# Will this change to a Trainium2 kernel pass its check?

The kernel runs 3 model parts in a row (ditl, mixerb, mamba370) on the 8 cores of one Trainium2 chip. It is written with Tile and Bass and kept as a source tree under src/, which a build step joins into one file. The check builds it, runs it in the instruction-level simulator with the race detector on, and compares the outputs with a reference. The source before the change passes.

## The change

~~~diff
--- a/src/ditl/norm2.py
+++ b/src/ditl/norm2.py
@@ -4,12 +4,16 @@
 def statistics(k, c, half, bs):
     g = lambda n: getattr(k.t, n + str(half))
     ownernorm.stats(k, c, g("nss")[:], g("nvar")[:], g("nrs")[:], k.t.blk4[:].rearrange("p q b -> p (q b)"), bs)
-def emit(k, c, half, bs, bt):
-    t, p = k.t, k.pe
+def scaled(k, c, half, bs):
+    t = k.t
     g = lambda n: getattr(t, n + str(half))
     k.dve.wait_ge(*c.rows_norm)
     ownernorm.scaled(k, c, g("x1")[:], g("nrs")[:], t.mrows[:, SCALE2, :], t.mrows[:, SHIFT2, :], g("h2c")[:], g("h2n")[:], bs)
-    p.wait_ge(k.DVE, c.dve)
+    c.h2n = c.dve
+def leave(k, c, half, bt):
+    t, p = k.t, k.pe
+    g = lambda n: getattr(t, n + str(half))
+    p.wait_ge(k.DVE, c.h2n)
     p.wait_ge(*c.bank[bt])
     for f in range(2):
         mm = p.transpose(bf16(k, bt)[:, f * 128:f * 128 + 128], g("h2n")[:, f * 128:f * 128 + 128], t.id[:])
--- a/src/mixerb/token_mix.py
+++ b/src/mixerb/token_mix.py
@@ -4,7 +4,7 @@
 from src.mixerb import config as cfg
 UP_AT = (1, 2, 3)
 PARTS = ((0, 512), (512, 256))
-def emit(k, c, b, x, x_arrival, x_first):
+def emit(k, c, b, x, x_arrival, x_first, between=None):
     t, p, p0, a0 = k.t, k.pe, c.pe, c.act
     wtu, wtd = getattr(t, f"wtu{b}"), getattr(t, f"wtd{b}")
     tile = lambda a, i: a[:].rearrange("p (q i) c -> p i q c", i=2)[:, i]
@@ -39,6 +39,10 @@
         residual()
     p.wait_ge(getattr(k.X, f"th{b}"), exchange.ARRIVED)
     up(0), up(1), up(2)
+    extra = int(between is not None)
+    if between:
+        c.pe = p0 + 3
+        between(k, c)
     if not x_first:
         residual()
     down(0), down(1), down(2)
@@ -47,8 +51,8 @@
         k.act.wait_ge(k.PE, p0 + UP_AT[j])
         col = cfg.PER_BLOCK * b + cfg.BTU + j
         k.act.activation(t.tg[:, j, :], wide(k, 2 * (j % 2), 768), ACT.Gelu_apprx_tanh, bias=t.vcolM[:, col:col + 1]).then_inc(k.ACT, 1)
-    c.pe, c.act = p0 + 7, a0 + 3
-    c.acc = p0 + 6
+    c.pe, c.act = p0 + 7 + extra, a0 + 3
+    c.acc = p0 + 6 + extra
     c.bank[0] = c.bank[1] = (k.ACT, a0 + 3)
     c.bank[2] = c.bank[3] = (k.ACT, a0 + 2)
 
--- a/src/schedule.py
+++ b/src/schedule.py
@@ -104,7 +104,8 @@
     mod.along_rows(k, c, mod.SCALE2, 6)
     c.rows_norm = (k.ACT, c.act)
     norm2.statistics(k, c, 1, 2)
-    norm2.emit(k, c, 1, 2, 5)
+    norm2.scaled(k, c, 1, 2)
+    norm2.leave(k, c, 1, 5)
     attention.prepare(k, c, 0)
     oproj.own_rows(k, c, 0, 5)
     oproj.prepare(k, c, 0, 5, c.pe, c.rows1)
@@ -133,18 +134,18 @@
             mfold.bias(k, c, 0, 5)
             mfold.gain(k, c, 0)
             oproj.owner(k, c, 0, 6)
-            norm2.statistics(k, c, 0, 2)
-            norm2.emit(k, c, 0, 2, 7)
-            finish.prepare(k, c, 0)
-            mfold.token_rows(k, c, 1, 5)
+            warm.spin(k, c, 6, 2)
         else:
             mlp.down(k, c, 0, 0, c.hid0, (2, 3))
             mfold.bias(k, c, 1, 5)
             mfold.gain(k, c, 1)
-        token_mix.emit(k, c, b, full, arrival, x_first=b == 1)
+        token_mix.emit(k, c, b, full, arrival, b == 1, None if b else half0_norm)
         if b == 1:
             exchange.await_credits(k, "rows")
-        warm.spin(k, c, 7, 2)
+        if b == 0:
+            norm2.leave(k, c, 0, 2)
+            mfold.token_rows(k, c, 1, 3)
+        warm.spin(k, c, 3 + 4 * b, 2)
         channel_norm.emit(k, c, b)
         warm.spin(k, c, 2, 2)
         channel_mlp.emit(k, c, b)
@@ -155,6 +156,7 @@
             mlp.down(k, c, 0, 1, c.hid0, (4, 5))
             bfold.vectors(k, c, 2)
             bfold.diagonals(k, c)
+            warm.spin(k, c, 4, 2)
         channel_mlp.owner(k, c, b, 3)
         if b == 0:
             k.pool.wait_ge(k.PE, c.pe)
@@ -164,6 +166,10 @@
         if b == 0:
             channel_mlp.send(k, c, b, full)
     return x
+def half0_norm(k, c):
+    norm2.statistics(k, c, 0, 0)
+    norm2.scaled(k, c, 0, 0)
+    finish.prepare(k, c, 0)
 def while_norm_travels(k, c):
     channel_mlp.send(k, c, 1, k.t.y1f)
 def filler(k, c):
~~~

## Review

The change moves the half-0 statistics and scaled into token_mix block 0 and shifts banks and the PE count. Which banks do up and down use, and where does each PE, ACT and DVE count step in token_mix?

~~~text
$ cat -n src/mixerb/token_mix.py | sed -n '1,70p'
1	from src.common import exchange
2	from src.common.kit import ACT, wide
3	from src.common.stream import wait
4	from src.mixerb import config as cfg
5	UP_AT = (1, 2, 3)
6	PARTS = ((0, 512), (512, 256))
7	def emit(k, c, b, x, x_arrival, x_first):
8	    t, p, p0, a0 = k.t, k.pe, c.pe, c.act
9	    wtu, wtd = getattr(t, f"wtu{b}"), getattr(t, f"wtd{b}")
10	    tile = lambda a, i: a[:].rearrange("p (q i) c -> p i q c", i=2)[:, i]
11	    acc = lambda i, c0, n: wide(k, 4 + 2 * i, 768)[:, c0:c0 + n]
12	    def up(j):
13	        if j < 2:
14	            p.wait_ge(*c.bank[2 * j])
15	            p.wait_ge(*c.bank[2 * j + 1])
16	        else:
17	            p.wait_ge(k.ACT, a0 + 1)
18	        for i in range(2):
19	            for c0, n in PARTS:
20	                q = c0 // 256
21	                mm = p.matmul(wide(k, 2 * (j % 2), 768)[:, c0:c0 + n], lhsT=wtu[:, i, j * 128:j * 128 + 128], rhs=tile(t.hA, i)[:, q:q + n // 256, :], start=i == 0, stop=i == 1)
22	        mm.then_inc(k.PE, 1)
23	    def down(j):
24	        p.wait_ge(k.ACT, a0 + 1 + j)
25	        for i in range(2):
26	            for c0, n in PARTS:
27	                mm = p.matmul(acc(i, c0, n), lhsT=wtd[:, j, i * 128:i * 128 + 128], rhs=t.tg[:, j, c0:c0 + n], start=False, stop=j == 2)
28	            if j == 2 or i == 1:
29	                mm.then_inc(k.PE, 1)
30	    def residual():
31	        p.wait_ge(x_arrival, exchange.ARRIVED)
32	        for i in range(2):
33	            for c0, n in PARTS:
34	                q = c0 // 256
35	                p.wait_ge(*c.bank[4 + 2 * i + (c0 > 0)])
36	                p.matmul(acc(i, c0, n), lhsT=t.id[:], rhs=tile(x, i)[:, q:q + n // 256, :], start=True, stop=False)
37	    wait(k, p, cfg.l_tok(b))
38	    if x_first:
39	        residual()
40	    p.wait_ge(getattr(k.X, f"th{b}"), exchange.ARRIVED)
41	    up(0), up(1), up(2)
42	    if not x_first:
43	        residual()
44	    down(0), down(1), down(2)
45	    k.act.wait_ge(k.DVE, c.vcolM)
46	    for j in range(3):
47	        k.act.wait_ge(k.PE, p0 + UP_AT[j])
48	        col = cfg.PER_BLOCK * b + cfg.BTU + j
49	        k.act.activation(t.tg[:, j, :], wide(k, 2 * (j % 2), 768), ACT.Gelu_apprx_tanh, bias=t.vcolM[:, col:col + 1]).then_inc(k.ACT, 1)
50	    c.pe, c.act = p0 + 7, a0 + 3
51	    c.acc = p0 + 6
52	    c.bank[0] = c.bank[1] = (k.ACT, a0 + 3)
53	    c.bank[2] = c.bank[3] = (k.ACT, a0 + 2)
~~~

The difference splits norm2.emit into scaled and leave, and keeps the tail of the old function. What do the remaining lines of norm2.py do with banks, counts and sends?

~~~text
$ cat -n src/ditl/norm2.py | sed -n '1,50p'
1	from src.common import exchange, ownernorm
2	from src.common.kit import bf16
3	from src.ditl.modulation import SCALE2, SHIFT2
4	def statistics(k, c, half, bs):
5	    g = lambda n: getattr(k.t, n + str(half))
6	    ownernorm.stats(k, c, g("nss")[:], g("nvar")[:], g("nrs")[:], k.t.blk4[:].rearrange("p q b -> p (q b)"), bs)
7	def emit(k, c, half, bs, bt):
8	    t, p = k.t, k.pe
9	    g = lambda n: getattr(t, n + str(half))
10	    k.dve.wait_ge(*c.rows_norm)
11	    ownernorm.scaled(k, c, g("x1")[:], g("nrs")[:], t.mrows[:, SCALE2, :], t.mrows[:, SHIFT2, :], g("h2c")[:], g("h2n")[:], bs)
12	    p.wait_ge(k.DVE, c.dve)
13	    p.wait_ge(*c.bank[bt])
14	    for f in range(2):
15	        mm = p.transpose(bf16(k, bt)[:, f * 128:f * 128 + 128], g("h2n")[:, f * 128:f * 128 + 128], t.id[:])
16	    mm.then_inc(k.PE, 1)
17	    c.pe += 1
18	    k.act.wait_ge(k.PE, c.pe)
19	    k.act.copy(g("h2T")[:].rearrange("p (q f) s -> p f q s", f=2), bf16(k, bt, 256).rearrange("p (f q s) -> p f q s", f=2, q=4)).then_inc(k.ACT, 1)
20	    c.act += 1
21	    c.bank[bt] = (k.ACT, c.act)
22	    k.pool.wait_ge(k.ACT, c.act)
23	    exchange.gather_slots(k, c, g("h2")[:], g("h2T")[:].rearrange("p j s -> p (j s)"), f"h2{half}")
~~~

The reads showed up(0) and up(2) both writing wide(k, 0, 768), c.bank[0] set again at line 52 after the loop, and the new statistics placed on bank 0 between up(2) and the gelu loop. Hazards: bank 0 shared with up(2), the counts of PE, ACT and DVE, engine order, and bank 3 of later work. What are the lines of ownernorm?

~~~text
$ grep -rnE . src/common/ownernorm.py
1:from src.common.kit import ACT, ALU, f32
2:def squares(k, c, x, sums, scratch):
3:    k.act.wait_ge(k.DVE, c.dve)
4:    k.act.activation(scratch, x, ACT.Square, accum_out=sums[:, 1:2]).then_inc(k.ACT, 1)
5:    k.pool.wait_ge(k.DVE, c.dve)
6:    k.pool.tensor_scalar(sums[:, 2:3], sums[:, 0:1], -1.0, None, ALU.mult).then_inc(k.POOL, 1)
7:    c.act, c.pool = c.act + 1, c.pool + 1
8:    c.squared = (c.act, c.pool)
9:def stats(k, c, sums, var, rs, fold, bank):
10:    n, p = sums.shape[0], k.pe
11:    ps = f32(k, bank, 3, n)
12:    p.wait_ge(*c.bank[bank])
13:    p.matmul(ps, lhsT=k.t.epsr[:, 0:n], rhs=k.t.epsr[:, 128:131], start=True, stop=False)
14:    p.wait_ge(k.ACT, c.squared[0])
15:    p.wait_ge(k.POOL, c.squared[1])
16:    p.matmul(ps, lhsT=fold, rhs=sums, start=False, stop=True).then_inc(k.PE, 1)
17:    k.dve.wait_ge(k.PE, c.pe + 1)
18:    k.dve.tensor_scalar(var, ps[:, 2:3], ps[:, 0:1], ps[:, 1:2], ALU.mult, ALU.add).then_inc(k.DVE, 1)
19:    k.dve.wait_ge(k.DVE, c.dve + 1)
20:    k.dve.tensor_scalar(var, var, 1e-6, None, ALU.max).then_inc(k.DVE, 1)
21:    k.pool.wait_ge(k.DVE, c.dve + 2)
22:    k.pool.tensor_tensor(rs, var, k.t.mhalf[:n, 0:1], ALU.pow).then_inc(k.POOL, 1)
23:    c.dve, c.pe, c.pool = c.dve + 2, c.pe + 1, c.pool + 1
24:    c.rs[bank] = c.pool
25:def scaled(k, c, x, rs, gain, shift, mid, out, bank):
26:    v, d0, n = k.dve, c.dve, x.shape[0]
27:    v.scalar_tensor_tensor(mid, x, f32(k, bank, 1, n), gain, ALU.subtract, ALU.mult).then_inc(k.DVE, 1)
28:    v.wait_ge(k.DVE, d0 + 1)
29:    v.wait_ge(k.POOL, c.rs[bank])
30:    v.scalar_tensor_tensor(out, mid, rs, shift, ALU.mult, ALU.add).then_inc(k.DVE, 1)
31:    c.dve = d0 + 2
32:    c.bank[bank] = (k.DVE, d0 + 1)
~~~

Lines 11 and 21 of token_mix.py name wide from kit for bank spans, and norm2.py names bf16. Which bytes of PSUM do wide, bf16 and the other bank helpers address in kit?

~~~text
$ grep -rnE . src/common/kit.py
1:from types import SimpleNamespace
2:from concourse import mybir
3:F32, BF16 = mybir.dt.float32, mybir.dt.bfloat16
4:ALU, ACT, AX = mybir.AluOpType, mybir.ActivationFunctionType, mybir.AxisListType
5:HALVES = (1, 0)
6:def open_kit(tc, ins, t, banks, arrivals, gates, credits):
7:    nc = tc.nc
8:    k = SimpleNamespace(tc=tc, nc=nc, ins=ins, t=t, banks=banks, pe=nc.tensor, act=nc.scalar, dve=nc.vector, pool=nc.gpsimd, sp=nc.sync)
9:    for n in ("PE", "ACT", "DVE", "POOL"):
10:        setattr(k, n, tc.alloc_semaphore("count_" + n.lower()))
11:    k.X = SimpleNamespace(**{n: tc.alloc_semaphore("x_" + n, fresh=True) for n in arrivals})
12:    k.L = SimpleNamespace(**{n: tc.alloc_semaphore("l_" + n) for n in gates})
13:    k.C = SimpleNamespace(**{n: tc.alloc_semaphore("c_" + n, fresh=True) for n in credits})
14:    k.D = SimpleNamespace(**{n: tc.alloc_semaphore("d_" + n) for n in credits})
15:    return k
16:def start_counts(k):
17:    return SimpleNamespace(pe=0, act=0, dve=0, pool=0, sent=0, bank=[(k.PE, 0)] * 8, rs=[0] * 8)
18:def f32(k, b, n=512, p=128):
19:    return k.banks[:p, b, :n]
20:def bf16(k, b, n=1024, p=128):
21:    return k.banks[:p, b, :].bitcast(BF16)[:, :n]
22:def wide(k, b, n):
23:    return k.banks[:, b:b + 2, :].rearrange("p b c -> p (b c)")[:, :n]
~~~

The new hook calls finish.prepare between up(2) and residual, while the old code called it ahead of token_mix. What does finish.prepare issue, on which engines, and which counts does it step?

~~~text
$ grep -rnE . src/ditl/finish.py
1:from src.common import exchange, ownersum
2:from src.common.kit import ALU, f32
3:from src.ditl.modulation import GATE2, GATE2_BIAS
4:def prepare(k, c, half):
5:    t, v = k.t, k.dve
6:    v.wait_ge(k.DVE, c.dve)
7:    v.wait_ge(*c.rows2)
8:    v.tensor_tensor(getattr(t, f"xb2{half}")[:], getattr(t, f"x1{half}")[:], t.mrows[:, GATE2_BIAS, :], ALU.add).then_inc(k.DVE, 1)
9:    c.dve = c.xb2 = c.dve + 1
10:def emit(k, c, half, bank):
11:    t, v, d0 = k.t, k.dve, c.dve
12:    g = lambda n: getattr(t, n + str(half))
13:    ownersum.emit(k, c, g("recv"), [getattr(k.X, f"rs{half}{s}") for s in "ab"], exchange.ARRIVED, 4, bank)
14:    v.wait_ge(k.PE, c.pe)
15:    v.tensor_tensor(g("x2")[:], f32(k, bank, 256), t.mrows[:, GATE2, :], ALU.mult).then_inc(k.DVE, 1)
16:    v.wait_ge(k.DVE, d0 + 1)
17:    v.scalar_tensor_tensor(g("y0")[:], g("x2")[:], 1.0, g("xb2")[:], ALU.mult, ALU.add, accum_out=g("yss")[:, 0:1]).then_inc(k.DVE, 1)
18:    c.dve = c.y0[half] = d0 + 2
19:    c.bank[bank] = (k.DVE, d0 + 1)
20:def send(k, c, half):
21:    k.pool.wait_ge(k.DVE, c.y0[half])
22:    exchange.spread_rows(k, c, getattr(k.t, f"y0f{half}")[:], getattr(k.t, f"y0{half}")[:], f"y0{half}")
~~~

ownernorm.py line 11 puts the three statistics columns at bank 0, which wide(k, 0, 768) of up(2) covers too, and line 12 waits for c.bank[0]. The change moves mfold.token_rows for block 1 from bank 5 before token_mix to bank 3 after norm2.leave. Where are mfold's token_rows and the uses of c.bank[0], c.bank[2], c.squared or c.vcolM?

~~~text
$ grep -rnE 'c\.squared|c\.vcolM|def token_rows|c\.bank\[0|c\.bank\[2|import.*mfold|c\.bank = ' src
src/ditl/attention.py:63:    c.bank[0:4] = [(k.ACT, a0 + 1 + u) for u in range(4)]
src/mixerb/channel_mlp.py:52:            c.bank[0], c.bank[1] = (k.ACT, c.chT[0][0]), (k.DVE, c.chT[0][1])
src/mixerb/channel_mlp.py:53:            c.bank[2], c.bank[3] = (k.ACT, a0 + 4), (k.DVE, d0 + 1)
src/mixerb/fold.py:16:    c.vcolM = d0 + 3
src/mixerb/fold.py:18:def token_rows(k, c, b, bank):
src/mixerb/fold.py:35:    p.wait_ge(k.DVE, c.vcolM)
src/mixerb/channel_norm.py:46:        p.wait_ge(*c.bank[2 * i + half])
src/mixerb/token_mix.py:14:            p.wait_ge(*c.bank[2 * j])
src/mixerb/token_mix.py:15:            p.wait_ge(*c.bank[2 * j + 1])
src/mixerb/token_mix.py:45:    k.act.wait_ge(k.DVE, c.vcolM)
src/mixerb/token_mix.py:52:    c.bank[0] = c.bank[1] = (k.ACT, a0 + 3)
src/mixerb/token_mix.py:53:    c.bank[2] = c.bank[3] = (k.ACT, a0 + 2)
src/schedule.py:6:from src.mixerb import channel_mlp, channel_norm, config as mcfg, fold as mfold, token_mix, token_norm
src/common/ownernorm.py:8:    c.squared = (c.act, c.pool)
src/common/ownernorm.py:14:    p.wait_ge(k.ACT, c.squared[0])
src/common/ownernorm.py:15:    p.wait_ge(k.POOL, c.squared[1])
src/mamba370/decay.py:17:    p.wait_ge(*c.bank[0])
src/mamba370/decay.py:25:    c.bank[0] = (k.DVE, c.dve)
src/mamba370/decay.py:63:    p.wait_ge(*c.bank[0])
src/mamba370/decay.py:75:    c.bank[0] = (k.DVE, c.dve)
~~~

kit.py lines 18 to 23 index one banks tensor by bank number. Where are the banks and nss0 allocated, and under which Tile construct do the instructions run?

~~~text
$ grep -rnE 'banks|nss|blk4|tile_critical|critical|h2T|h2n|h2c|epsr' src
src/ditl/norm2.py:6:    ownernorm.stats(k, c, g("nss")[:], g("nvar")[:], g("nrs")[:], k.t.blk4[:].rearrange("p q b -> p (q b)"), bs)
src/ditl/norm2.py:11:    ownernorm.scaled(k, c, g("x1")[:], g("nrs")[:], t.mrows[:, SCALE2, :], t.mrows[:, SHIFT2, :], g("h2c")[:], g("h2n")[:], bs)
src/ditl/norm2.py:15:        mm = p.transpose(bf16(k, bt)[:, f * 128:f * 128 + 128], g("h2n")[:, f * 128:f * 128 + 128], t.id[:])
src/ditl/norm2.py:19:    k.act.copy(g("h2T")[:].rearrange("p (q f) s -> p f q s", f=2), bf16(k, bt, 256).rearrange("p (f q s) -> p f q s", f=2, q=4)).then_inc(k.ACT, 1)
src/ditl/norm2.py:23:    exchange.gather_slots(k, c, g("h2")[:], g("h2T")[:].rearrange("p j s -> p (j s)"), f"h2{half}")
src/ditl/mlp.py:5:def up(k, c, half, banks):
src/ditl/mlp.py:11:        b = banks[m % 2]
src/ditl/mlp.py:21:    c.bank[banks[0]], c.bank[banks[1]] = (k.ACT, a0 + 3), (k.ACT, a0 + 4)
src/ditl/mlp.py:22:def down(k, c, half, i, hid, banks):
src/ditl/mlp.py:26:    for b in banks:
src/ditl/mlp.py:30:        for n, b in enumerate(banks):
src/ditl/mlp.py:35:    k.act.copy(g("part")[:, i, 0:512], f32(k, banks[0])).then_inc(k.ACT, 1)
src/ditl/mlp.py:37:    k.dve.tensor_copy(g("part")[:, i, 512:1024], f32(k, banks[1])).then_inc(k.DVE, 1)
src/ditl/mlp.py:39:    c.bank[banks[0]], c.bank[banks[1]] = (k.ACT, c.act), (k.DVE, c.dve)
src/ditl/plan.py:20:        ("xb", [128, 256], F32), ("x1", [128, 256], F32), ("xb2", [128, 256], F32), ("nss", [128, 3], F32), ("nsq", [128, 256], BF16),
src/ditl/plan.py:21:        ("nvar", [128, 1], F32), ("nrs", [128, 1], F32), ("h2c", [128, 256], F32), ("h2n", [128, 256], BF16), ("h2T", [128, 8, 32], BF16),
src/ditl/modulation.py:76:                    mm = k.pe.matmul(k.banks[32 * q:32 * q + 32, bank, at:at + 128], lhsT=col.to_broadcast([128, 32]), rhs=t.id[:], start=term == 0, stop=term == 1)
src/ditl/oproj.py:15:            mm = p.matmul(k.banks[32 * q:32 * q + 32, bank, :256], lhsT=t.pick[:, 16 - 16 * i:48 - 16 * i], rhs=t.x[:, 2 * half + i, q * 256:q * 256 + 256], start=i == 0, stop=i == 1)
src/ditl/oproj.py:25:def project(k, c, half, i, bt, banks):
src/ditl/oproj.py:35:    for n, b in enumerate(banks):
src/ditl/oproj.py:39:    k.act.copy(g("opart")[:, i, 0:512], f32(k, banks[0])).then_inc(k.ACT, 1)
src/ditl/oproj.py:41:    k.dve.tensor_copy(g("opart")[:, i, 512:1024], f32(k, banks[1])).then_inc(k.DVE, 1)
src/ditl/oproj.py:43:    c.bank[bt], c.bank[banks[0]], c.bank[banks[1]] = (k.ACT, a0 + 1), (k.ACT, a0 + 2), (k.DVE, c.dve)
src/ditl/oproj.py:54:    v.scalar_tensor_tensor(g("x1")[:], g("x1")[:], 1.0, g("xb")[:], ALU.mult, ALU.add, accum_out=g("nss")[:, 0:1]).then_inc(k.DVE, 1)
src/ditl/oproj.py:57:    ownernorm.squares(k, c, g("x1")[:], g("nss"), g("nsq")[:])
src/main.py:23:    with arena.open_arena(nc, memory.REGIONS) as (t, banks):
src/main.py:24:        k = kit.open_kit(tc, ins, t, banks, schedule.ARRIVALS, schedule.GATES, schedule.CREDITS)
src/main.py:27:        with tc.tile_critical(name="layers", done=done):
src/mixerb/fold.py:24:            mm = p.matmul(k.banks[32 * q:32 * q + 32, bank, n * 256:n * 256 + 256], lhsT=t.ones[0:1, 0:32], rhs=t.trow[:, 2 * b + n, q * 256:q * 256 + 256], start=True, stop=True)
src/schedule.py:51:    done[(k.end, 1)] = [getattr(t, n)[:] for n in vars(t) if n not in stored] + [k.banks[:]]
src/common/ownersum.py:5:    out = lambda q: k.banks[32 * q:32 * q + 32, bank, :256]
src/common/kit.py:6:def open_kit(tc, ins, t, banks, arrivals, gates, credits):
src/common/kit.py:8:    k = SimpleNamespace(tc=tc, nc=nc, ins=ins, t=t, banks=banks, pe=nc.tensor, act=nc.scalar, dve=nc.vector, pool=nc.gpsimd, sp=nc.sync)
src/common/kit.py:19:    return k.banks[:p, b, :n]
src/common/kit.py:21:    return k.banks[:p, b, :].bitcast(BF16)[:, :n]
src/common/kit.py:23:    return k.banks[:, b:b + 2, :].rearrange("p b c -> p (b c)")[:, :n]
src/common/arena.py:24:    with nc.sbuf_tensor("arena", [128, LIMIT - ORIGIN - 64], mybir.dt.uint8) as _, nc.psum_tensor("banks", [128, 8, 512], F32) as banks:
src/common/arena.py:28:        yield t, banks
src/common/setup.py:5:    ("blk3", [128, 3, 32], F32), ("blk4", [128, 4, 32], F32), ("blkr", [128, 3, 32], F32), ("mhalf", [128, 4], F32),
src/common/setup.py:6:    ("zero", [128, 128], F32), ("mask32", [128, 128], F32), ("mask", [128, 128], BF16), ("junk", [128, 4], F32), ("heard", [128, 8, 4], F32), ("epsr", [1, 132], F32),
(52 lines in all)
~~~

The greps showed that fold.py holds the functions, that arena.py line 24 makes banks one raw PSUM tensor, and that main.py line 27 runs the layers in tile_critical. What do bias, gain and token_rows write, and where do they wait?

~~~text
$ cat -n src/mixerb/fold.py | sed -n '1,60p'
1	from src.common.kit import ALU, bf16, f32
2	from src.common.stream import wait
3	from src.mixerb import config as cfg
4	def columns(k, c, bank):
5	    t, d0 = k.t, c.dve
6	    wait(k, k.pe, cfg.L_VEC)
7	    k.pe.wait_ge(*c.bank[bank])
8	    k.pe.transpose(bf16(k, bank, 40), t.vrowM[:], t.id[:40, :40]).then_inc(k.PE, 1)
9	    k.dve.wait_ge(k.PE, c.pe + 1)
10	    k.dve.tensor_copy(t.vcolM[:], bf16(k, bank, 40)).then_inc(k.DVE, 1)
11	    k.dve.wait_ge(k.DVE, d0 + 1)
12	    for b in cfg.BLOCKS:
13	        at = cfg.PER_BLOCK * b + cfg.BC
14	        k.dve.tensor_copy(getattr(t, f"bcb{b}")[:], t.vcolM[:, at:at + 6]).then_inc(k.DVE, 1)
15	    c.pe, c.dve = c.pe + 1, d0 + 3
16	    c.vcolM = d0 + 3
17	    c.bank[bank] = (k.DVE, d0 + 1)
18	def token_rows(k, c, b, bank):
19	    t, p = k.t, k.pe
20	    wait(k, p, cfg.L_VEC)
21	    p.wait_ge(*c.bank[bank])
22	    for n in range(2):
23	        for q in range(3):
24	            mm = p.matmul(k.banks[32 * q:32 * q + 32, bank, n * 256:n * 256 + 256], lhsT=t.ones[0:1, 0:32], rhs=t.trow[:, 2 * b + n, q * 256:q * 256 + 256], start=True, stop=True)
25	    mm.then_inc(k.PE, 1)
26	    c.pe += 1
27	    k.act.wait_ge(k.PE, c.pe)
28	    k.act.copy(t.tgb[:, 2 * b:2 * b + 2, :].rearrange("p n c -> p (n c)"), f32(k, bank, 512, 96)).then_inc(k.ACT, 1)
29	    c.act = c.tgb = c.act + 1
30	    c.bank[bank] = (k.ACT, c.act)
31	def bias(k, c, b, bank):
32	    t, p, v = k.t, k.pe, k.dve
33	    w, bcb, col = getattr(t, f"wcu{b}"), getattr(t, f"bcb{b}"), cfg.PER_BLOCK * b
34	    wait(k, p, cfg.l_up(b))
35	    p.wait_ge(k.DVE, c.vcolM)
36	    p.wait_ge(*c.bank[bank])
37	    for m in range(3):
38	        for kk in range(6):
39	            mm = p.matmul(f32(k, bank)[:, m:m + 1], lhsT=w[:, kk, m * 128:m * 128 + 128], rhs=bcb[:, kk:kk + 1], start=kk == 0, stop=kk == 5)
40	    mm.then_inc(k.PE, 1)
41	    c.pe = c.raw = c.pe + 1
42	    v.wait_ge(k.PE, c.pe)
43	    v.tensor_tensor(getattr(t, f"bupf{b}")[:], f32(k, bank, 3), t.vcolM[:, col + cfg.BUP:col + cfg.BUP + 3], ALU.add).then_inc(k.DVE, 1)
44	    c.dve += 1
45	    c.bank[bank] = (k.DVE, c.dve)
46	def gain(k, c, b):
47	    t, v = k.t, k.dve
48	    w, col = getattr(t, f"wcu{b}"), cfg.PER_BLOCK * b + cfg.GC
49	    v.wait_ge(k.PE, c.raw)
50	    for kk in range(6):
51	        v.tensor_scalar(w[:, kk, :], w[:, kk, :], t.vcolM[:, col + kk:col + kk + 1], None, ALU.mult).then_inc(k.DVE, 1)
52	    c.dve += 6
53	    c.wcu[b] = c.dve
~~~

The statistics of half 0 wait for c.squared, which ownernorm.squares sets. The visible lines of oproj.py showed only part of owner. What do lines 44 to 57 do?

~~~text
$ cat -n src/ditl/oproj.py | sed -n '40,57p'
40	    k.dve.wait_ge(k.PE, p0 + 3)
41	    k.dve.tensor_copy(g("opart")[:, i, 512:1024], f32(k, banks[1])).then_inc(k.DVE, 1)
42	    c.pe, c.act, c.dve = p0 + 3, a0 + 2, c.dve + 1
43	    c.bank[bt], c.bank[banks[0]], c.bank[banks[1]] = (k.ACT, a0 + 1), (k.ACT, a0 + 2), (k.DVE, c.dve)
44	    k.pool.wait_ge(k.ACT, c.act)
45	    k.pool.wait_ge(k.DVE, c.dve)
46	    exchange.scatter_tile(k, c, g("orecv")[:, i, :], g("opart")[:, i, :], f"mix{half}{'ab'[i]}")
47	def owner(k, c, half, bank):
48	    t, v, d0 = k.t, k.dve, c.dve
49	    g = lambda n: getattr(t, n + str(half))
50	    ownersum.emit(k, c, g("orecv"), [getattr(k.X, f"mix{half}{s}") for s in "ab"], exchange.ARRIVED, 4, bank)
51	    v.wait_ge(k.PE, c.pe)
52	    v.tensor_tensor(g("x1")[:], f32(k, bank, 256), t.mrows[:, GATE1, :], ALU.mult).then_inc(k.DVE, 1)
53	    v.wait_ge(k.DVE, d0 + 1)
54	    v.scalar_tensor_tensor(g("x1")[:], g("x1")[:], 1.0, g("xb")[:], ALU.mult, ALU.add, accum_out=g("nss")[:, 0:1]).then_inc(k.DVE, 1)
55	    c.dve = d0 + 2
56	    c.bank[bank] = (k.DVE, d0 + 1)
57	    ownernorm.squares(k, c, g("x1")[:], g("nss"), g("nsq")[:])
~~~

main.py line 27 opens a tile_critical region. Does Tile add waits between instructions inside such a region, or does it leave the order to the author's semaphores?

~~~text
$ grep -rnE tile_critical docs
(library or docs, not printed)
~~~

The grep pointed to 02-tile.md line 118, which says that Tile puts no waits of its own between the instructions of a critical section's body. For bank 0, statistics with bs 0 follow up(2) on PE, with no wait for the third gelu.

## Verdict

1. The change calls half0_norm inside block 0 of token_mix, after up(2) and before residual, with statistics on bank 0 instead of bank 2 ahead of token_mix.
2. Before, kit.py lines 22 to 23 and token_mix.py line 21 gave banks 0 and 1 to up(0) and up(2), and in block 0 only residual, on banks 4 to 7, stood on PE between up(2) and the down steps on the same banks.
3. Now ownernorm.py lines 11 to 16 write columns 0 to 2 of bank 0 right after up(2). Line 12 waits for c.bank[0], which token_mix.py line 52 renews only after the hook, so the entry is from before token_mix. Lines 14 and 15 wait for c.squared, set by oproj.py line 57 before token_mix.
4. The third gelu, token_mix.py lines 47 to 49, waits for p0 + 3, which up(2) gives, and reads bank 0 on ACT. Nothing orders it with the PE write: main.py line 27 is a tile_critical section, and Tile puts no waits of its own between the instructions of its body.
5. Counts close: the statistics give p0 + 4, the down steps 4 more, so p0 + 8 and c.acc p0 + 7 agree with extra.
6. Banks 2 and 3: leave and token_rows wait for c.bank (token_mix.py line 53), and ACT sets it again. No blocking cycle was found: gelus 0 to 2 need no work of the hook.
7. Bank 0 weighs most.

Forecast: data race.

## The check

~~~text
tile_stack_ditl_mixerb_mamba370.py: 39 modules, 1782 lines
E   concourse.bass_interp.WorkerRaceCondition: Worker process crashed during simulation: 1 (exit code 1), 2 (exit code 1), 3 (exit code 1), 4 (exit code 1), 5 (exit code 1), 6 (exit code 1), 7 (exit code 1), 8 (exit code 1)
E   Worker 1 raised bass_rust.PsumBankConflict: PSUM bank conflict (core 0): Activation READ(banks) and the earlier PE WRITE(banks) both use PSUM bank 0, partitions 0-31, and nothing orders them: the earlier instruction is PE instruction #477 and engine Activation is only synchronized with PE instructions through #475. Two engines may not access one 2048-byte PSUM bank within the same 32-partition quadrant at the same time, reads included and whether or not their bytes overlap (here partitions 0-127 on PE and 0-127 on Activation): the bank is one single-ported RAM per partition and the hardware does not arbitrate. On trn2 the NEFF runs to completion and NRT reports TRAINIUM_NC_ERROR_TYPE_PSUM_COLLISION (NRT_EXEC_COMPLETED_WITH_ERR, code 1004), a colliding read can return corrupted data and a colliding Activation or DVE write is mostly dropped; measured for every pairing of a PE write, an Activation read or write and a DVE read or write in one block, clean across quadrants and across banks. Order the two with a semaphore wait, or put them on different banks. (neuron-cc's scheduler fen
E   Prior Instruction I-1358 :  PE Matmult wait:S[count_pool]>=19 out=[dt.float32@banks_set:[[4096, 128], [1, 3]]] in=[dt.float32@timed_kernel/nss0_203_set:[[3, 128], [1, 3]], dt.float32@timed_kernel/blk4_114_set:[[128, 128], [1, 128]]] start_tensor_calc=False stop_tensor_calc=True tile_size=(128, 128) tile_position=(0, 0)  update:S[count_pe]++1 layer=timed_kernel
E   Current Instruction I-1403 : ACT Activation wait:S[count_pe]>=71 out=[dt.bfloat16@timed_kernel/tg_165_set+1536:[[2304, 128], [1, 768]]] in=[dt.float32@banks_set:[[4096, 128], [1, 768]], dt.float32@timed_kernel/vcolM_250_set+2:[[40, 128], [1, 1]], 1, 0] func=ActivationFunctionType.Gelu_apprx_tanh  update:S[count_act]++1 layer=timed_kernel
E   Prior WRITE AP: PhysicalAccessPattern(ap=[[4096, 128], [1, 3]], offset=0, dtype=dt.float32, dynamic_ap_info=None, memref='banks', memsetref='banks_set', shape_register=None, bass_ap=None)
E   Current READ AP: PhysicalAccessPattern(ap=[[4096, 128], [1, 768]], offset=0, dtype=dt.float32, dynamic_ap_info=None, memref='banks', memsetref='banks_set', shape_register=None, bass_ap=None)
E   Prior Instruction Traceback:
E     File "test_sim_stack_ditl_mixerb_mamba370.py", line 1161, in test_tile_stack_ditl_mixerb_mamba370
E       _rtest()
E     File "test_sim_stack_ditl_mixerb_mamba370.py", line 867, in test_tile_stack_ditl_mixerb_mamba370
E       _ret = tile_stack_ditl_mixerb_mamba370_kernel(tc, ins, outs)
E     File "src/main.py:28, in tile_stack_ditl_mixerb_mamba370_kernel
E       done.update(schedule__emit(k))
E     File "src/schedule.py:34, in schedule__emit
E       x = schedule__mixer(k, c)
E     File "src/schedule.py:142, in schedule__mixer
E       mixerb_token_mix__emit(k, c, b, full, arrival, b == 1, None if b else schedule__half0_norm)
E     File "src/mixerb/token_mix.py:45, in mixerb_token_mix__emit
E       between(k, c)
E     File "src/schedule.py:170, in schedule__half0_norm
E       ditl_norm2__statistics(k, c, 0, 0)
E     File "src/ditl/norm2.py:6, in ditl_norm2__statistics
E       common_ownernorm__stats(k, c, g("nss")[:], g("nvar")[:], g("nrs")[:], k.t.blk4[:].rearrange("p q b -> p (q b)"), bs)
E     File "src/common/ownernorm.py:16, in common_ownernorm__stats
E       p.matmul(ps, lhsT=fold, rhs=sums, start=False, stop=True).then_inc(k.PE, 1)
E   Current Instruction Traceback:
E     File "test_sim_stack_ditl_mixerb_mamba370.py", line 1161, in test_tile_stack_ditl_mixerb_mamba370
E       _rtest()
E     File "test_sim_stack_ditl_mixerb_mamba370.py", line 867, in test_tile_stack_ditl_mixerb_mamba370
E       _ret = tile_stack_ditl_mixerb_mamba370_kernel(tc, ins, outs)
E     File "src/main.py:28, in tile_stack_ditl_mixerb_mamba370_kernel
E       done.update(schedule__emit(k))
E     File "src/schedule.py:34, in schedule__emit
E       x = schedule__mixer(k, c)
E     File "src/schedule.py:142, in schedule__mixer
E       mixerb_token_mix__emit(k, c, b, full, arrival, b == 1, None if b else schedule__half0_norm)
E     File "src/mixerb/token_mix.py:53, in mixerb_token_mix__emit
E       k.act.activation(t.tg[:, j, :], common_kit__wide(k, 2 * (j % 2), 768), common_kit__ACT.Gelu_apprx_tanh, bias=t.vcolM[:, col:col + 1]).then_inc(k.ACT, 1)
E   (The other workers' errors are in this exception's `raised`, and on stderr.)
1 failed
~~~

## Finding the cause

The run answered the question: PsumBankConflict between the statistics matmul at ownernorm.py line 16 and the third gelu at token_mix.py line 53, on bank 0. One question stayed open: diag shares bytes with trow, a tensor that token_rows for block 1 now reads later. What writes diag and wo2?

~~~text
$ grep -rnE 'diag|wo2' src
src/schedule.py:158:            bfold.diagonals(k, c)
src/mamba370/config.py:22:        [(t.wo2[:], chunks(g("w_o")))],
src/mamba370/plan.py:8:LATE = [("wo2", [128, 2, 1024], BF16), ("diag", [128, 4, 4, 128], BF16)]
src/mamba370/conv.py:28:    k.pe.wait_ge(k.DVE, c.diag)
src/mamba370/conv.py:30:        mm = k.pe.matmul(f32(k, b, 256), lhsT=k.t.diag[:, ch, j, :], rhs=k.t.uT[:, ch, j:j + 256], start=j == 0, stop=j == 3)
src/mamba370/fold.py:40:def diagonals(k, c):
src/mamba370/fold.py:45:            v.tensor_scalar(t.diag[:, ch, j, :], t.id[:], t.vcolS[:, at:at + 1], None, ALU.mult).then_inc(k.DVE, 1)
src/mamba370/fold.py:46:    c.dve = c.diag = c.dve + 16
src/mamba370/fold.py:58:        v.tensor_scalar(t.wo2[:, kk, :], t.wo2[:, kk, :], t.vcolS[:, cfg.GO + kk:cfg.GO + kk + 1], 0.5, ALU.mult, ALU.mult).then_inc(k.DVE, 1)
src/mamba370/fold.py:59:    c.dve = c.wo2 = d0 + 10
src/mamba370/out.py:11:            mm = p.matmul(f32(k, banks[o]), lhsT=t.yT[:, pr, i * 128:i * 128 + 128], rhs=t.wo2[:, pr, n * 512:n * 512 + 512], start=pr == 0, stop=pr == 1)
~~~

The conflict is with the third gelu, which reads what up(2) wrote, so another bank is wanted for the statistics that residual later orders by its own c.bank waits. In the changed token_mix.py, does residual look c.bank up after the hook has run, and for each bank from 4 to 7?

~~~text
$ cat -n src/mixerb/token_mix.py | sed -n '28,60p'
28	            if j == 2 or i == 1:
29	                mm.then_inc(k.PE, 1)
30	    def residual():
31	        p.wait_ge(x_arrival, exchange.ARRIVED)
32	        for i in range(2):
33	            for c0, n in PARTS:
34	                q = c0 // 256
35	                p.wait_ge(*c.bank[4 + 2 * i + (c0 > 0)])
36	                p.matmul(acc(i, c0, n), lhsT=t.id[:], rhs=tile(x, i)[:, q:q + n // 256, :], start=True, stop=False)
37	    wait(k, p, cfg.l_tok(b))
38	    if x_first:
39	        residual()
40	    p.wait_ge(getattr(k.X, f"th{b}"), exchange.ARRIVED)
41	    up(0), up(1), up(2)
42	    extra = int(between is not None)
43	    if between:
44	        c.pe = p0 + 3
45	        between(k, c)
46	    if not x_first:
47	        residual()
48	    down(0), down(1), down(2)
49	    k.act.wait_ge(k.DVE, c.vcolM)
50	    for j in range(3):
51	        k.act.wait_ge(k.PE, p0 + UP_AT[j])
52	        col = cfg.PER_BLOCK * b + cfg.BTU + j
53	        k.act.activation(t.tg[:, j, :], wide(k, 2 * (j % 2), 768), ACT.Gelu_apprx_tanh, bias=t.vcolM[:, col:col + 1]).then_inc(k.ACT, 1)
54	    c.pe, c.act = p0 + 7 + extra, a0 + 3
55	    c.acc = p0 + 6 + extra
56	    c.bank[0] = c.bank[1] = (k.ACT, a0 + 3)
57	    c.bank[2] = c.bank[3] = (k.ACT, a0 + 2)
~~~

A bank from 4 to 7 must have a c.bank entry that covers its last readers when the hook runs. In the changed src/schedule.py, which calls ahead of the hook use banks 4 to 7, and how is half0_norm written?

~~~text
$ cat -n src/schedule.py | sed -n '118,178p'
118	    hid = c.hid
119	    attention.results(k, c, 0)
120	    mlp.down(k, c, 1, 0, hid, (0, 1))
121	    mlp.down(k, c, 1, 1, hid, (4, 5))
122	    mfold.columns(k, c, 6)
123	    mfold.token_rows(k, c, 0, 2)
124	    oproj.project(k, c, 0, 0, 7, (2, 3))
125	    oproj.project(k, c, 0, 1, 7, (2, 3))
126	    finish.emit(k, c, 1, 1)
127	def mixer(k, c):
128	    t = k.t
129	    x, sums, full, arrival = t.y01[:96, :], t.yss1[:96, :], t.y0f1, k.X.y01
130	    for b in mcfg.BLOCKS:
131	        token_norm.emit(k, c, b, x, sums, 3)
132	        if b == 0:
133	            finish.send(k, c, 1)
134	            mfold.bias(k, c, 0, 5)
135	            mfold.gain(k, c, 0)
136	            oproj.owner(k, c, 0, 6)
137	            warm.spin(k, c, 6, 2)
138	        else:
139	            mlp.down(k, c, 0, 0, c.hid0, (2, 3))
140	            mfold.bias(k, c, 1, 5)
141	            mfold.gain(k, c, 1)
142	        token_mix.emit(k, c, b, full, arrival, b == 1, None if b else half0_norm)
143	        if b == 1:
144	            exchange.await_credits(k, "rows")
145	        if b == 0:
146	            norm2.leave(k, c, 0, 2)
147	            mfold.token_rows(k, c, 1, 3)
148	        warm.spin(k, c, 3 + 4 * b, 2)
149	        channel_norm.emit(k, c, b)
150	        warm.spin(k, c, 2, 2)
151	        channel_mlp.emit(k, c, b)
152	        if b == 0:
153	            mlp.up(k, c, 0, (4, 5))
154	            c.hid0 = c.hid
155	        else:
156	            mlp.down(k, c, 0, 1, c.hid0, (4, 5))
157	            bfold.vectors(k, c, 2)
158	            bfold.diagonals(k, c)
159	            warm.spin(k, c, 4, 2)
160	        channel_mlp.owner(k, c, b, 3)
161	        if b == 0:
162	            k.pool.wait_ge(k.PE, c.pe)
163	            exchange.credit(k, "rows")
164	        x, sums = getattr(t, f"xn{b}")[:], getattr(t, f"xss{b}")[:]
165	        full, arrival = (t.xA, t.y1f)[b], getattr(k.X, f"xn{b}")
166	        if b == 0:
167	            channel_mlp.send(k, c, b, full)
168	    return x
169	def half0_norm(k, c):
170	    norm2.statistics(k, c, 0, 0)
171	    norm2.scaled(k, c, 0, 0)
172	    finish.prepare(k, c, 0)
173	def while_norm_travels(k, c):
174	    channel_mlp.send(k, c, 1, k.t.y1f)
175	def filler(k, c):
176	    finish.emit(k, c, 0, 5)
177	    finish.send(k, c, 0)
~~~

fold.py of mamba370 multiplies into diag at line 45 on v, behind token_norm of block 1, which waits for c.tgb on DVE. The new spin on bank 2 in schedule.py line 159 follows bfold.vectors on bank 2. Does vectors set c.bank[2] so that the spin waits for its reader, and is v DVE?

~~~text
$ cat -n src/mamba370/fold.py | sed -n '1,60p'
1	import math
2	from src.common.kit import ALU, bf16
3	from src.common.stream import wait
4	from src.mamba370 import config as cfg
5	def constants(k, c):
6	    t, g = k.t, k.pool
7	    g.memset(t.euler[:], math.e).then_inc(k.POOL, 1)
8	    c.pool += 1
9	    g.memset(t.tri[:], 1.0).then_inc(k.POOL, 1)
10	    g.memset(t.uT[:], 0.0).then_inc(k.POOL, 1)
11	    g.wait_ge(k.POOL, c.pool + 1)
12	    g.affine_select(t.tri[:, 0:128], t.tri[:, 0:128], [[1, 128]], ALU.is_ge, 0.0, base=0, channel_multiplier=-1).then_inc(k.POOL, 1)
13	    c.pool = c.tri = c.pool + 3
14	def vectors(k, c, bank):
15	    t, v, d0 = k.t, k.dve, c.dve
16	    wait(k, k.pe, cfg.L_VEC)
17	    k.pe.wait_ge(*c.bank[bank])
18	    k.pe.transpose(bf16(k, bank, 26), t.vrowS[:], t.id[:26, :26]).then_inc(k.PE, 1)
19	    v.wait_ge(k.PE, c.pe + 1)
20	    v.tensor_copy(t.vcolS[:], bf16(k, bank, 26)).then_inc(k.DVE, 1)
21	    wait(k, v, cfg.L_VEC)
22	    v.tensor_copy(t.hbf[:], t.hb[:, 0:2, :]).then_inc(k.DVE, 1)
23	    for u in range(2):
24	        s = slice(64 * u, 64 * u + 64)
25	        v.tensor_scalar(t.skf[s, :], t.hb[s, 2, u:4:2], 0.5, None, ALU.mult).then_inc(k.DVE, 1)
26	    v.wait_ge(k.DVE, d0 + 4)
27	    for pr in range(2):
28	        v.tensor_scalar(t.dsk[:, pr, :], t.id[:], t.skf[:, pr:pr + 1], None, ALU.mult).then_inc(k.DVE, 1)
29	    c.pe, c.dve = c.pe + 1, d0 + 6
30	    c.dsk = d0 + 6
31	    c.bank[bank] = (k.DVE, d0 + 1)
32	def rates(k, c):
33	    t = k.t
34	    k.pool.wait_ge(k.DVE, c.dsk)
35	    k.pool.tensor_tensor(t.na[:], t.euler[:, 0:4], t.hbf[:, 1, :], ALU.pow).then_inc(k.POOL, 1)
36	    c.pool += 1
37	    k.dve.wait_ge(k.POOL, c.pool)
38	    k.dve.tensor_scalar(t.na[:], t.na[:], -1.0, None, ALU.mult).then_inc(k.DVE, 1)
39	    c.dve = c.na = c.dve + 1
40	def diagonals(k, c):
41	    t, v = k.t, k.dve
42	    for ch in range(4):
43	        for j in range(4):
44	            at = cfg.TAP + 2 * j + (ch if ch < 2 else ch + 6)
45	            v.tensor_scalar(t.diag[:, ch, j, :], t.id[:], t.vcolS[:, at:at + 1], None, ALU.mult).then_inc(k.DVE, 1)
46	    c.dve = c.diag = c.dve + 16
47	def weights(k, c):
48	    t, v, d0 = k.t, k.dve, c.dve
49	    wait(k, v, cfg.L_W)
50	    for kk in range(6):
51	        v.tensor_scalar(t.wb[:, kk, :], t.wb[:, kk, :], t.vcolS[:, cfg.GA + kk:cfg.GA + kk + 1], None, ALU.mult).then_inc(k.DVE, 1)
52	    v.wait_ge(k.DVE, d0 + 2)
53	    for kk in range(2):
54	        v.scalar_tensor_tensor(t.wb[:, kk, :], t.wb[:, 6 + kk, :], t.vcolS[:, cfg.GA + 6 + kk:cfg.GA + 7 + kk], t.wb[:, kk, :], ALU.mult, ALU.add).then_inc(k.DVE, 1)
55	    c.wb = d0 + 8
56	    wait(k, v, cfg.L_WO)
57	    for kk in range(2):
58	        v.tensor_scalar(t.wo2[:, kk, :], t.wo2[:, kk, :], t.vcolS[:, cfg.GO + kk:cfg.GO + kk + 1], 0.5, ALU.mult, ALU.mult).then_inc(k.DVE, 1)
59	    c.dve = c.wo2 = d0 + 10
~~~

half0_norm needs a bank whose last entry covers its readers; schedule.py lines 124 and 125 name bank 7 in oproj.project. Which calls in schedule.py pass bank 7?

~~~text
$ grep -rnE '\b7\b' src/schedule.py
71:    warm.spin(k, c, 3, 7)
77:    warm.spin(k, c, 4, 7)
95:    oproj.own_rows(k, c, 1, 7)
102:    oproj.prepare(k, c, 1, 7, own, c.rows1)
124:    oproj.project(k, c, 0, 0, 7, (2, 3))
125:    oproj.project(k, c, 0, 1, 7, (2, 3))
~~~

mamba370/fold.py lines 31 and 41 answered both: vectors renews c.bank[2] for the spin, and diagonals run on DVE behind token_norm of block 1. Bank 7 was last handed to project at schedule.py line 125, whose entry is an ACT count, and residual reads c.bank[7] after the hook. Does the kernel pass with the statistics on bank 7?

The message names the statistics matmul of half 0 (ownernorm.py line 16, from schedule.py line 170) as PE writer of bank 0, and the third gelu (token_mix.py line 53) as ACT reader of it. up(2) writes wide(k, 0, 768), banks 0 and 1, and gives p0 + 3, for which that gelu waits. The change sets half0_norm on bank 0 right behind up(2); its wait on c.bank[0] holds the entry from before token_mix, since line 56 renews it after the hook. PE therefore goes on to write bank 0 while ACT may still read it. Bank 7 has no user between the hook and residual, which waits for c.bank[7] at line 35 after scaled has set it to the DVE count of its read.

~~~diff
--- a/src/schedule.py
+++ b/src/schedule.py
@@ -167,8 +167,8 @@
             channel_mlp.send(k, c, b, full)
     return x
 def half0_norm(k, c):
-    norm2.statistics(k, c, 0, 0)
-    norm2.scaled(k, c, 0, 0)
+    norm2.statistics(k, c, 0, 7)
+    norm2.scaled(k, c, 0, 7)
     finish.prepare(k, c, 0)
 def while_norm_travels(k, c):
     channel_mlp.send(k, c, 1, k.t.y1f)
~~~

The conflict on bank 0 should go away, as the statistics no longer share a bank with up(2). residual waits for the DVE read of bank 7 before it writes there, and no wait of the hook depends on a later PE step. The kernel likely passes with unchanged results.

~~~text
tile_stack_ditl_mixerb_mamba370.py: 39 modules, 1782 lines
Relative error of output 0 in the simulator: 2.356e-03
Relative error of output 1 in the simulator: 5.168e-03
Relative error of output 2 in the simulator: 6.840e-03
1 passed
~~~

## Why

In src/schedule.py, half0_norm put the half-0 statistics on bank 0, and token_mix.py called it right after up(2), which writes banks 0 and 1 for the third gelu. The statistics waited for c.bank[0], but token_mix renews that entry only after emitting the gelus, so PE could write bank 0 before ACT had read it. The changed kernel's run raised PsumBankConflict under WorkerRaceCondition, naming the matmul at ownernorm.py line 16 and that gelu. With only the bank number altered from 0 to 7 in statistics and scaled, the kernel passed; no run kept bank 0 with a wait for the gelu.

To carry away: here the write on bank 0, whose c.bank entry did not yet record the pending gelu, failed, while bank 7, whose entry scaled renewed before residual looked it up, held.

Read before the verdict: src/mixerb/token_mix.py:1-70, src/ditl/norm2.py:1-50, src/mixerb/fold.py:1-60, src/ditl/oproj.py:40-57.
